# Will this change to a Trainium2 kernel pass its check?

The kernel runs 3 model parts in a row (olmo, olmoed, whisper) on the 8 cores of one Trainium2 chip. It is written with Tile and Bass and kept as a source tree under src/, which a build step joins into one file. The check builds it, runs it in the instruction-level simulator with the race detector on, and compares the outputs with a reference. The source before the change passes.

## The change

~~~diff
--- a/src/whisper/cross_kv.py
+++ b/src/whisper/cross_kv.py
@@ -22,43 +22,44 @@
             self.fill.emit(1)
         if self.tiles == t + 1:
             self.fill.flush()
-    def frames(self, half):
-        return slice(384 * half, 384 * half + 384)
+    def frames(self, part, parts):
+        n = KEYS // parts
+        return slice(n * part, n * (part + 1))
     def mem_tiles(self, t, half):
         k = self.k
-        at = f"k{(2 * t + half) % 3}" if t < 3 else f"S{t % 2}{'ab'[half]}"
+        at = f"k{(2 * t + half) % 3}" if t < 2 else f"S{t % 2}{'ab'[half]}"
         ps = k.bank(at, [128, 5, 128], BF, "memT_ps")
         transposes(k, ps, [k.mem_raw[t][:, 5 * half + i::KT] for i in range(5)])
         self.fill.flush()
         [copy] = copies(k, "DA"[half] if self.n_T >= PLAN["e0"] else "A")
         self.n_T += 1
         self.fill.later(copy, self.memT[:, 5 * half:5 * half + 5, 128 * t:128 * t + 128], ps[:])
-    def keys(self, half, i):
-        k, nc, frames = self.k, self.k.nc, self.frames(half)
+    def keys(self, third, i):
+        k, nc, frames = self.k, self.k.nc, self.frames(third, 3)
         if i == 0:
             self.fill.flush()
-            self.kp = [k.bank((("k0", "k1"), ("k2", "k1"))[half][p], name="k_ps") for p in range(2)]
+            self.kp = [k.bank((("k0", "k1"), ("k2", "k1"), ("k0", "k1"))[third][p], name="k_ps") for p in range(2)]
         for p, ps in enumerate(self.kp):
             weight = k.w_ck[:, i, 128 * p:128 * p + 128]
-            nc.tensor.matmul(ps[:, 0:384], weight, self.memT[:, i, frames], start=(i == 0), stop=(i == KT - 1))
+            nc.tensor.matmul(ps[:, 0:256], weight, self.memT[:, i, frames], start=(i == 0), stop=(i == KT - 1))
         if i == KT - 1:
-            if half == 0:
+            if third == 0:
                 vbias_columns(k, "t0")
             for p, ps in enumerate(self.kp):
-                self.fill.later(nc.scalar.activation, self.KTp[:, p, frames], ps[:, 0:384], AF.Identity, bias=k.vb[:, p:p + 1])
+                self.fill.later(nc.scalar.activation, self.KTp[:, p, frames], ps[:, 0:256], AF.Identity, bias=k.vb[:, p:p + 1])
     def last_head_keys(self, first, _):
         k, nc = self.k, self.k.nc
         if first == 0:
-            self.k4 = k.bank("k0", name="k4_ps")
+            self.k4 = k.bank("k2", name="k4_ps")
         for i in (first, first + 1):
             for half in range(2):
-                out, frames = self.k4[64 * half:64 * half + 64, 0:384], self.memT[:, i, self.frames(half)]
+                out, frames = self.k4[64 * half:64 * half + 64, 0:384], self.memT[:, i, self.frames(half, 2)]
                 nc.tensor.matmul(out, k.w_ck[:, i, 256:320], frames, start=(i == 0), stop=(i == KT - 1))
         if first == KT - 2:
             self.keys_done = True
             for half in range(2):
                 rows = slice(64 * half, 64 * half + 64)
-                dst = self.KTp[64:128, 2, self.frames(half)]
+                dst = self.KTp[64:128, 2, self.frames(half, 2)]
                 self.fill.later(nc.scalar.activation, dst, self.k4[rows, 0:384], AF.Identity, bias=k.vb[rows, 2:3])
     def values(self, t, part):
         k = self.k
--- a/src/whisper/loads.py
+++ b/src/whisper/loads.py
@@ -17,10 +17,11 @@
 def first_loads(k):
     k.maps("mem_raw")
     rows = row_parts(k, "b_k", "b_v", "b_q", "b_o", "b_cq", "b_co", "b_down")
-    return [audio(k, (0, 1), PLAN["piece"]), audio(k, (2, 3), PLAN["piece"]), Load(*gb_parts(k, "a"), *gb_parts(k, "cm"), *rows, *vbias_parts(k))]
+    first = [audio(k, (0, 1), PLAN["piece"]), weight(k, "w_ck", PLAN["piece"])]
+    return [*first, Load(*gb_parts(k, "a"), *gb_parts(k, "cm"), *rows, *vbias_parts(k))]
 def input_loads(k):
-    names = ("w_k", "w_v", "w_q", "w_ck")
-    return [*(weight(k, n) for n in names), audio(k, (4, 5)), Load(*out_parts(k, "w_o"))]
+    qkv = [weight(k, n) for n in ("w_k", "w_v", "w_q")]
+    return [*qkv, audio(k, (2, 3)), audio(k, (4, 5)), Load(*out_parts(k, "w_o"))]
 def query_loads(k):
     return [weight(k, "w_cq", PLAN["piece"])]
 def value_weight_loads(k):
--- a/src/whisper/plan.py
+++ b/src/whisper/plan.py
@@ -30,12 +30,12 @@
     reuse={"mixA": "mix", "down0": "mix", "x2": "x1", "rows": "x1", "down1": "mixB", "rows1": "outputs"},
 )
 PLAN = {
-    "ln_a": 8, "warm_a": 2, "qkvw": 4, "e3w": 14, "e4w": 17, "e5w": 2, "ln_m": 4,
-    "e0": 8, "e1": 10, "e2": 19, "ln_c": 1, "cq": 1, "per_pair": 2,
+    "ln_a": 5, "warm_a": 2, "qkvw": 4, "e3w": 14, "e4w": 17, "e5w": 2, "ln_m": 4,
+    "e0": 4, "keys": 10, "e1": 10, "e2": 23, "ln_c": 0, "cq": 1, "per_pair": 2,
     "rescale_at": 3,
     "piece": 1280,
-    "kv_order": "T00 T01 T10 T11 T20 T21 T30 T31 K00 T40 K01 T41 K02 K03 T50 K04 T51 K05 K06 K07 K08 K09 "
-                "K10 K11 K12 K13 K14 K15 K16 K17 K18 K19 H0 H2 H4 H6 H8 "
+    "kv_order": "T00 T01 T10 T11 K00 K01 K02 K03 K04 K05 K06 K07 K08 K09 T20 T21 T30 T31 T40 T41 T50 T51 "
+                "K10 K11 K12 K13 K14 K15 K16 K17 K18 K19 K20 K21 K22 K23 K24 K25 K26 K27 K28 K29 H0 H2 H4 H6 H8 "
                 "V00 V01 V10 V11 V20 V21 V30 V31 V40 V41 V50 V51",
     "v_evac": "AAADDD",
 }
--- a/src/whisper/stages.py
+++ b/src/whisper/stages.py
@@ -29,7 +29,9 @@
 def start(k):
     k.fill.emit(PLAN["e0"])
     k.fill.flush()
-    k.gb_a = gain_bias_evac(k, "a", gain_bias_rows(k, "a", "k0"), k.nc.scalar.copy)[0]
+    k.gb_a = gain_bias_evac(k, "a", gain_bias_rows(k, "a", "k2"), k.nc.scalar.copy)[0]
+    k.fill.emit(PLAN["keys"])
+    k.fill.flush()
 def first_norm(k, arrived):
     keep_warm_behind(k, PLAN["ln_a"], "S1", arrived)
     hT = ln_input(k)
--- a/src/whisper/vectors.py
+++ b/src/whisper/vectors.py
@@ -35,8 +35,8 @@
 def vbias_columns(k, at):
     ps = k.bank(at, [128, 20], BF, "vbT")
     k.nc.tensor.transpose(ps[:], k.vbias[:], k.c.ident[0:20, 0:20])
-    k.nc.vector.tensor_copy(k.tile("vb", [128, 8], F32, "const")[:], ps[:, 0:8])
-    k.nc.vector.tensor_copy(k.tile("bcv", [128, 12], area="const")[:], ps[:, 8:20])
+    k.nc.scalar.copy(k.tile("vb", [128, 8], F32, "const")[:], ps[:, 0:8])
+    k.nc.scalar.copy(k.tile("bcv", [128, 12], area="const")[:], ps[:, 8:20])
 def open_with_bias(k, ps, name):
     row_on_all(k, ps, k.row[name][:, 0:ps.free_size()], stop=False)
 
~~~

## Review

The diff moves the first third of the fill's key matmuls, K00 to K09, into start() and changes banks of the fill's units and the bank of gain_bias_rows for gb a, from k0 to k2; vbias_columns keeps t0. Which lines of src/ take or name banks, and who else uses those names?

~~~text
$ grep -rnE '\.bank\(|def bank|"(k[0-2]|t[0-9]|S[01][ab]?)"|vbias_columns|gain_bias_rows' src
src/olmoed/down.py:7:    ps_y = [k.bank(f"sums{n}", [T, HALF], name="ps_y") for n in range(2)]
src/olmoed/overflow.py:23:    ps = k.bank("sums0", [T, DT], name="ps_y")
src/whisper/cross_attn.py:12:    qps = k.bank("S0a", name="q_ps")
src/whisper/cross_attn.py:30:        S = {s: k.bank(f"S{s}", [128, 2, 512], name="sc_ps") for s in heads}
src/whisper/cross_attn.py:52:    ps = k.bank("t0", name="a_ps")
src/whisper/cross_attn.py:60:    ol = k.bank("k2", name="ol_ps")
src/whisper/cross_attn.py:63:        st = k.bank(("S0a", "S0b", "S1a", "S1b")[t % 4], name="st_ps")
src/whisper/cross_attn.py:108:    keep_warm(k, PLAN["e3w"], "S1")
src/whisper/cross_attn.py:109:    yps = k.bank("t0", name="y2_ps")
src/whisper/cross_attn.py:122:    keep_warm(k, PLAN["e4w"], "k0")
src/whisper/stages.py:13:from src.whisper.vectors import gain_bias_evac, gain_bias_rows
src/whisper/stages.py:32:    k.gb_a = gain_bias_evac(k, "a", gain_bias_rows(k, "a", "k0"), k.nc.scalar.copy)[0]
src/whisper/stages.py:34:    keep_warm_behind(k, PLAN["ln_a"], "S1", arrived)
src/whisper/stages.py:39:    keep_warm(k, PLAN["warm_a"], "S1")
src/whisper/stages.py:41:    keep_warm(k, PLAN["qkvw"], "S1", 256)
src/whisper/cross_kv.py:6:from src.whisper.vectors import vbias_columns
src/whisper/cross_kv.py:30:        ps = k.bank(at, [128, 5, 128], BF, "memT_ps")
src/whisper/cross_kv.py:40:            self.kp = [k.bank((("k0", "k1"), ("k2", "k1"))[half][p], name="k_ps") for p in range(2)]
src/whisper/cross_kv.py:46:                vbias_columns(k, "t0")
src/whisper/cross_kv.py:52:            self.k4 = k.bank("k0", name="k4_ps")
src/whisper/cross_kv.py:68:            self.vp = k.bank(f"k{self.n % 2}", name="v_ps")
src/whisper/mlp.py:10:    keep_warm(k, PLAN["e5w"], "k0")
src/whisper/mlp.py:11:    ps = k.bank("t0", name="sum_ps")
src/whisper/mlp.py:19:    U = [k.bank(at, name="up_ps") for at in ("k0", "k1", "k2", "t0")]
src/whisper/mlp.py:33:    for h, at in enumerate((("S0a", "S0b"), ("S1a", "S1b"))):
src/whisper/mlp.py:35:        sums = [k.bank(b, [128, 4, COLS // 2], name="dn_ps") for b in at]
src/whisper/plan.py:16:BANK = {"k0": 0, "k1": 1, "k2": 2, "t0": 3, "S0": 4, "S0a": 4, "S0b": 5, "S1": 6, "S1a": 6, "S1b": 7}
src/whisper/vectors.py:26:def gain_bias_rows(k, t, at):
src/whisper/vectors.py:28:    ps = k.bank(at, [128, KT, n], BF, "gbT_" + t)
src/whisper/vectors.py:35:def vbias_columns(k, at):
src/whisper/vectors.py:36:    ps = k.bank(at, [128, 20], BF, "vbT")
src/whisper/self_attn.py:7:from src.whisper.vectors import gain_bias_evac, gain_bias_rows, open_with_bias
src/whisper/self_attn.py:10:    k_ps, v_ps = k.bank("S0a", name="k_s_ps"), k.bank("S0b", name="v_s_ps")
src/whisper/self_attn.py:12:    q_ps = k.bank("t0", name="q_s_ps")
src/whisper/self_attn.py:39:    s_ps, t_ps = k.bank("S1a", name="sa_ps"), k.bank("S1b", name="st_s_ps")
src/whisper/self_attn.py:45:    gb = gain_bias_rows(k, "cm", "k1")
src/whisper/self_attn.py:59:    O, L = k.bank("S0a", [128, 3, HALF], name="o_s_ps"), k.bank("S0b", [128, 3, HALF], name="l_s_ps")
src/whisper/self_attn.py:74:    yps = k.bank("t0", name="y1_ps")
src/whisper/layernorm.py:18:    for (_, ks), at in zip(EVAC, ("S0a", "S1a", "S0b", "S1b")):
src/whisper/layernorm.py:19:        ps = k.bank(at, [128, len(ks), T], BF, f"tr_{tag}{at}")
(70 lines in all)
~~~

The grep listed the bank takers, with k1 taken by gain_bias_rows at self_attn.py line 45 while the fill also takes k1. What does cross_kv.py hold in whole: fill order, waits, evacuation and bank takes?

~~~text
$ cat -n src/whisper/cross_kv.py | sed -n '1,80p'
1	from src.common.isa import AF, BF
2	from src.common.order import apart
3	from src.common.products import contract, copies, transposes
4	from src.whisper.config import GH, KEYS, KT
5	from src.whisper.plan import PLAN
6	from src.whisper.vectors import vbias_columns
7	class CrossKV:
8	    def __init__(self, k):
9	        self.k, self.fill, self.n, self.n_T, self.keys_done, self.tiles = k, k.fill, 0, 0, False, 0
10	        self.memT = k.tile("memT", [128, KT, KEYS], area="later", at=44)
11	        self.KTp = k.tile("KTp", [128, 3, KEYS], area="later", at=59)
12	        k.nc.gpsimd.memset(self.KTp[0:64, 2, :], 0.0)
13	        unit = {"T": self.mem_tiles, "K": self.keys, "H": self.last_head_keys, "V": self.values}
14	        for what in PLAN["kv_order"].split():
15	            self.fill.add(unit[what[0]], int(what[1]), int(what[2:] or 0))
16	    def need_keys(self):
17	        while not self.keys_done:
18	            self.fill.emit(1)
19	        self.fill.flush()
20	    def need_values(self, t):
21	        while self.tiles <= t:
22	            self.fill.emit(1)
23	        if self.tiles == t + 1:
24	            self.fill.flush()
25	    def frames(self, half):
26	        return slice(384 * half, 384 * half + 384)
27	    def mem_tiles(self, t, half):
28	        k = self.k
29	        at = f"k{(2 * t + half) % 3}" if t < 3 else f"S{t % 2}{'ab'[half]}"
30	        ps = k.bank(at, [128, 5, 128], BF, "memT_ps")
31	        transposes(k, ps, [k.mem_raw[t][:, 5 * half + i::KT] for i in range(5)])
32	        self.fill.flush()
33	        [copy] = copies(k, "DA"[half] if self.n_T >= PLAN["e0"] else "A")
34	        self.n_T += 1
35	        self.fill.later(copy, self.memT[:, 5 * half:5 * half + 5, 128 * t:128 * t + 128], ps[:])
36	    def keys(self, half, i):
37	        k, nc, frames = self.k, self.k.nc, self.frames(half)
38	        if i == 0:
39	            self.fill.flush()
40	            self.kp = [k.bank((("k0", "k1"), ("k2", "k1"))[half][p], name="k_ps") for p in range(2)]
41	        for p, ps in enumerate(self.kp):
42	            weight = k.w_ck[:, i, 128 * p:128 * p + 128]
43	            nc.tensor.matmul(ps[:, 0:384], weight, self.memT[:, i, frames], start=(i == 0), stop=(i == KT - 1))
44	        if i == KT - 1:
45	            if half == 0:
46	                vbias_columns(k, "t0")
47	            for p, ps in enumerate(self.kp):
48	                self.fill.later(nc.scalar.activation, self.KTp[:, p, frames], ps[:, 0:384], AF.Identity, bias=k.vb[:, p:p + 1])
49	    def last_head_keys(self, first, _):
50	        k, nc = self.k, self.k.nc
51	        if first == 0:
52	            self.k4 = k.bank("k0", name="k4_ps")
53	        for i in (first, first + 1):
54	            for half in range(2):
55	                out, frames = self.k4[64 * half:64 * half + 64, 0:384], self.memT[:, i, self.frames(half)]
56	                nc.tensor.matmul(out, k.w_ck[:, i, 256:320], frames, start=(i == 0), stop=(i == KT - 1))
57	        if first == KT - 2:
58	            self.keys_done = True
59	            for half in range(2):
60	                rows = slice(64 * half, 64 * half + 64)
61	                dst = self.KTp[64:128, 2, self.frames(half)]
62	                self.fill.later(nc.scalar.activation, dst, self.k4[rows, 0:384], AF.Identity, bias=k.vb[rows, 2:3])
63	    def values(self, t, part):
64	        k = self.k
65	        if part == 0:
66	            self.fill.flush()
67	            self.n += 1
68	            self.vp = k.bank(f"k{self.n % 2}", name="v_ps")
69	        ps, steps = self.vp, range(5 * part, 5 * part + 5)
70	        contract(k, ps[:, 0:320], lambda i: self.memT[:, i, 128 * t:128 * t + 128], lambda i: k.w_cv[:, i, :], steps, part == 0, part == 1)
71	        if part == 1:
72	            self.tiles += 1
73	            [copy] = copies(k, PLAN["v_evac"][t])
74	            self.fill.later(self.store_values, copy, t, ps)
75	    def store_values(self, copy, t, ps):
76	        evac = copy(self.k.Vaug[:, t, :, 0:64], ps[:, 0:320].rearrange("p (h d) -> p h d", h=GH))
77	        apart(self.k, evac, self.k.ones_fill[t], "values and ones are alternating columns, which Tile takes as one span")
~~~

The grep listed stages.py lines 32 to 41 as the start, the first norm and the warm-up calls. What order do the stages emit the fill in, and where does the fill flush in stages.py?

~~~text
$ cat -n src/whisper/stages.py | sed -n '1,78p'
1	from src.common.order import Fill
2	from src.common.place import Side
3	from src.common.products import keep_warm, keep_warm_behind
4	from src.whisper.config import HALF, T
5	from src.whisper.cross_attn import cross_attention, cross_maxima, cross_output, cross_queries
6	from src.whisper.cross_kv import CrossKV
7	from src.whisper.layernorm import ln_gathered, ln_input
8	from src.whisper.loads import down_loads, query_loads, value_loads, value_weight_loads
9	from src.whisper.masks import build_perm, copy_x_own, finish_masks
10	from src.whisper.mlp import mlp
11	from src.whisper.plan import PHASE, PLAN
12	from src.whisper.self_attn import project_qkv, self_attention, self_output
13	from src.whisper.vectors import gain_bias_evac, gain_bias_rows
14	def receive_buffers(k):
15	    shared = PHASE.tiles(k)
16	    for t, n in ((k.recs_f, 3), (k.recmA, 1), (k.recmB, 2)):
17	        k.nc.gpsimd.memset(t[:, 8 * n * HALF:], 0.0)
18	    k.recs = k.recs_f[:, 0:24 * HALF].rearrange("p (r c) -> p r c", r=8)
19	    k.recd = (k.recd0[:], k.recd1[:])
20	    return shared
21	def prepare(k):
22	    k.maps("gates")
23	    k.side = Side(k, "const")
24	    build_perm(k)
25	    finish_masks(k)
26	def prepare_keys(k):
27	    k.fill = Fill()
28	    k.kv = CrossKV(k)
29	def start(k):
30	    k.fill.emit(PLAN["e0"])
31	    k.fill.flush()
32	    k.gb_a = gain_bias_evac(k, "a", gain_bias_rows(k, "a", "k0"), k.nc.scalar.copy)[0]
33	def first_norm(k, arrived):
34	    keep_warm_behind(k, PLAN["ln_a"], "S1", arrived)
35	    hT = ln_input(k)
36	    copy_x_own(k)
37	    return hT
38	def self_attention_half(k, hT):
39	    keep_warm(k, PLAN["warm_a"], "S1")
40	    qkv = project_qkv(k, hT)
41	    keep_warm(k, PLAN["qkvw"], "S1", 256)
42	    self_attention(k, *qkv)
43	    k.stream(query_loads(k), behind=k.ex.let_go(k.mix[0:1, 0, 0:1]))
44	    k.nc.gpsimd.memset(k.recf[:, 1:], 0.0)
45	    k.fill.emit(PLAN["e1"])
46	    sent = self_output(k)
47	    k.stream(value_weight_loads(k), behind=sent)
48	    k.fill.emit(PLAN["e2"])
49	def cross_attention_half(k):
50	    hT = ln_gathered(k, k.rec1, k.gb_c, k.perm[:], "c")
51	    k.stream(value_loads(k), behind=k.gates["ln_c"])
52	    cross_queries(k, hT)
53	    diag = cross_maxima(k)
54	    k.stream(down_loads(k), behind=k.gates["maxima"])
55	    cross_attention(k, diag)
56	    cross_output(k)
57	def last_norm(k):
58	    k.hT_m = ln_gathered(k, k.rec2, k.gb_m, k.c.ident[0:T, 0:T], "m")
59	def last_product(k):
60	    mlp(k, k.hT_m)
~~~

cross_kv.py places memT at 44 and KTp at 59 of area later, and K09 now writes KTp inside start (stages.py line 29 on), before first_norm and self_attention; the old one wrote it after line 45. Which tiles does plan.py place in the areas, and with what reuse?

~~~text
$ cat -n src/whisper/plan.py | sed -n '1,45p'
1	from src.common.arena import Span
2	from src.common.exchange import Phase
3	from src.common.isa import F32
4	from src.whisper.config import COLS, GH, HALF, PAD, T
5	AREAS = {
6	    "early": Span("mid", 0, 64),
7	    "later": Span("low"),
8	    "act": Span("turn", 12),
9	    "act_m": Span("turn", 0, 8),
10	    "x": Span("turn", 8, 4),
11	    "const": Span("rest", 4, 4),
12	    "act_c": Span("rest", 8, 14),
13	    "recv": Span("rest", 23.75),
14	}
15	EARLY = ("w_k", "w_v", "w_q", "w_ck", "w_cq", "w_o")
16	BANK = {"k0": 0, "k1": 1, "k2": 2, "t0": 3, "S0": 4, "S0a": 4, "S0b": 5, "S1": 6, "S1a": 6, "S1b": 7}
17	PHASE = Phase(
18	    "recv",
19	    {
20	        **{name: ([128, n * (8 * HALF + PAD)],) for name, n in (("recs_f", 3), ("recmA", 1), ("recmB", 2))},
21	        "rec1": ([T, 8, 86], F32),
22	        "mrec": ([T, GH], F32),
23	        "orec": ([128, GH, HALF],),
24	        "rec2": ([T, 8, 86], F32),
25	        "recd0": ([T, 8, COLS // 2],),
26	        "recd1": ([T, 8, COLS // 2],),
27	        "recf": ([T, 8, COLS],),
28	    },
29	    sets=("mix", "x1", "maxima", "outputs", "mixB"),
30	    reuse={"mixA": "mix", "down0": "mix", "x2": "x1", "rows": "x1", "down1": "mixB", "rows1": "outputs"},
31	)
32	PLAN = {
33	    "ln_a": 8, "warm_a": 2, "qkvw": 4, "e3w": 14, "e4w": 17, "e5w": 2, "ln_m": 4,
34	    "e0": 8, "e1": 10, "e2": 19, "ln_c": 1, "cq": 1, "per_pair": 2,
35	    "rescale_at": 3,
36	    "piece": 1280,
37	    "kv_order": "T00 T01 T10 T11 T20 T21 T30 T31 K00 T40 K01 T41 K02 K03 T50 K04 T51 K05 K06 K07 K08 K09 "
38	                "K10 K11 K12 K13 K14 K15 K16 K17 K18 K19 H0 H2 H4 H6 H8 "
39	                "V00 V01 V10 V11 V20 V21 V30 V31 V40 V41 V50 V51",
40	    "v_evac": "AAADDD",
41	}
~~~

stages.py shows start, first_norm and self_attention_half in that order, with e1 and e2 emitted after self_attention. The area of memT and KTp is set by a placement in arena code; how does a tile get its offset there, and what guards an overlap?

~~~text
$ cat -n src/common/arena.py | sed -n '1,75p'
1	from itertools import combinations, cycle
2	from typing import NamedTuple
3	from concourse import mybir
4	from src.common.isa import BF, F32, PSUM
5	KIB = 1024
6	ZONES = {"low": (0, 64), "mid": (64, 32), "high": (96, 32), "turn": (128, 32), "const": (160, 8), "rest": (168, 39.75)}
7	BANK_BYTES = 2048
8	class Span(NamedTuple):
9	    zone: str
10	    lo: float = 0
11	    size: float | None = None
12	    over: tuple = ()
13	    def range(self):
14	        start, whole = ZONES[self.zone]
15	        first = int((start + self.lo) * KIB)
16	        return first, first + int((whole - self.lo if self.size is None else self.size) * KIB)
17	def check_areas(layer, spans):
18	    for m, n in combinations(spans, 2):
19	        (a, b), (c, d) = spans[m].range(), spans[n].range()
20	        assert b <= c or d <= a or m in spans[n].over or n in spans[m].over, f"{layer}: areas {m} and {n} share bytes"
21	class Area:
22	    def __init__(self, pool, name, span):
23	        self.pool, self.name, self.places = pool, name, {}
24	        self.lo, self.hi = span.range()
25	        self.next = self.lo
26	    def tile(self, name, shape, dtype=BF, at=None):
27	        size = mybir.dt.size(dtype)
28	        for n in shape[1:]:
29	            size *= n
30	        size = -(-size // 32) * 32
31	        if at is not None:
32	            offset = self.lo + int(at * KIB)
33	        else:
34	            offset, room = self.places.setdefault(name, (self.next, size))
35	            assert size <= room, f"{name}: the first tile of this name was smaller"
36	            self.next = max(self.next, offset + room)
37	        assert self.lo <= offset and offset + size <= self.hi, f"{name}: area {self.name} is {offset + size - self.hi} bytes too small"
38	        return self.pool.tile(shape, dtype, name=name, tag=f"{name}_{offset}", offset=offset)
39	class Arena:
40	    def __init__(self, tc, stack):
41	        self.sbuf = stack.enter_context(tc.tile_pool(name="arena", bufs=1))
42	        self.psum = stack.enter_context(tc.tile_pool(name="banks", bufs=1, space=PSUM))
43	    def areas(self, layer, spans):
44	        check_areas(layer, spans)
45	        return {name: Area(self.sbuf, f"{layer}.{name}", span) for name, span in spans.items()}
46	    def bank(self, i, shape, dtype=F32, name="ps"):
47	        return self.psum.tile(shape, dtype, name=f"{name}_b{i}", tag=f"{name}_b{i}", offset=BANK_BYTES * i)
48	class Banks:
49	    def __init__(self, arena, names, turn):
50	        self.arena, self.names, self.turn = arena, names, cycle(turn)
51	    def tile(self, at, shape, dtype=F32, name="ps"):
52	        return self.arena.bank(self.names.get(at, at), shape, dtype, name)
53	    def next(self, shape, dtype=F32):
54	        return self.arena.bank(next(self.turn), shape, dtype)
~~~

arena.py line 32 fixes memT at 44 KiB and KTp at 59 KiB of low, and line 17 compares areas alone, not tiles of one area. The diff also reorders loads.py, so which tiles and orders does each load use, and what else lies in later?

~~~text
$ cat -n src/whisper/loads.py | sed -n '1,62p'
1	from src.common.stream import Load, by_partition, weight_load
2	from src.whisper.config import COLS, D, HID, KT
3	from src.whisper.plan import EARLY, PLAN
4	from src.whisper.vectors import gb_parts, row_parts, vbias_parts
5	def weight(k, name, piece=None):
6	    return weight_load(k, name, "early" if name in EARLY else "later", piece)
7	def audio(k, tiles, piece=None):
8	    for t in tiles:
9	        k.mem_raw[t] = k.tile(f"mem_raw{t}", [128, D], area="early")
10	    return Load(*((k.mem_raw[t], k.ins["mem"][128 * t:128 * t + 128, :]) for t in tiles), piece=piece)
11	def out_parts(k, name):
12	    src = k.ins[name][:, :].rearrange("(g c) n -> c g n", g=4)
13	    t = k.tile(name, [128, 4, 3, COLS], area="early" if name in EARLY else "later")
14	    k.nc.gpsimd.memset(t[64:128, :, 2, :], 0.0)
15	    cuts = ((t[:, :, 0, :], 0, 128), (t[:, :, 1, :], 128, 256), (t[0:64, :, 2, :], 256, 320))
16	    return [(t, out, src[lo:hi, :, :]) for out, lo, hi in cuts]
17	def first_loads(k):
18	    k.maps("mem_raw")
19	    rows = row_parts(k, "b_k", "b_v", "b_q", "b_o", "b_cq", "b_co", "b_down")
20	    return [audio(k, (0, 1), PLAN["piece"]), audio(k, (2, 3), PLAN["piece"]), Load(*gb_parts(k, "a"), *gb_parts(k, "cm"), *rows, *vbias_parts(k))]
21	def input_loads(k):
22	    names = ("w_k", "w_v", "w_q", "w_ck")
23	    return [*(weight(k, n) for n in names), audio(k, (4, 5)), Load(*out_parts(k, "w_o"))]
24	def query_loads(k):
25	    return [weight(k, "w_cq", PLAN["piece"])]
26	def value_weight_loads(k):
27	    return [weight(k, "w_cv")]
28	def value_loads(k):
29	    t, src = k.tile("w_up", [128, KT, HID], area="later"), by_partition(k.ins["w_up"])
30	    up = [(t, t[:, i:i + 2, :], src[:, i:i + 2, :]) for i in range(0, KT, 2)]
31	    return [Load(*up, *out_parts(k, "w_co"))]
32	def down_loads(k):
33	    k.w_down = [k.tile(f"w_down{j}", [128, D], area="later") for j in range(5)]
34	    return [Load(*((t, k.ins["w_down"][128 * j:128 * j + 128, :]) for j, t in enumerate(k.w_down)))]
~~~

cross_kv.py lines 19 to 35 rest on fill.emit, fill.flush and fill.later, and stages.py line 1 takes Fill from order.py. In what order do queued evacuations come out, and what do emit and flush bind?

~~~text
$ cat -n src/common/order.py | sed -n '1,60p'
1	from concourse import mybir
2	class Pipeline:
3	    def __init__(self, k, name, *hops):
4	        self.sems = {h: k.tc.alloc_semaphore(f"{name}_{h}") for h in hops}
5	        self.count, self.done = dict.fromkeys(hops, 0), {}
6	        self.section = k.tc.tile_critical(name=name, done=self.done)
7	    def __enter__(self):
8	        self.section.__enter__()
9	        return self
10	    def __exit__(self, *error):
11	        for hop, n in self.count.items():
12	            self.done.setdefault((self.sems[hop], n), [])
13	        return self.section.__exit__(*error)
14	    def signal(self, hop, instruction, tiles=()):
15	        instruction.then_inc(self.sems[hop], 1)
16	        self.count[hop] += 1
17	        if tiles:
18	            self.done[self.sems[hop], self.count[hop]] = list(tiles)
19	    def wait(self, engine, hop, count=None):
20	        engine.wait_ge(self.sems[hop], self.count[hop] if count is None else count)
21	class Fill:
22	    def __init__(self):
23	        self.units, self.late = [], []
24	    def add(self, fn, *args):
25	        self.units.append((fn, args))
26	    def emit(self, n):
27	        for _ in range(min(n, len(self.units))):
28	            fn, args = self.units.pop(0)
29	            fn(*args)
30	    def drain(self):
31	        self.emit(len(self.units))
32	        self.flush()
33	    def later(self, fn, *args, **how):
34	        self.late.append((fn, args, how))
35	    def flush(self):
36	        while self.late:
37	            fn, args, how = self.late.pop(0)
38	            fn(*args, **how)
39	def follow(tc, later, earlier, why):
40	    sync = mybir.DependencyInfo(mybir.DependencyClass.Sync, mybir.DependencyReason.DATA)
41	    tc.add_manual_dep(later, earlier.ins.name, sync, reason=why)
42	def apart(k, a, b, why):
43	    k.tc.declare_no_dep(a.ins, b.ins, reason=why)
~~~

The first grep put gain_bias_rows at self_attn.py line 45 on k1 and S1a, S1b at line 39; the diff moves the T20 to T31 units behind that, where T40 to T51 already were. Which banks and evacuations are live there, and in what order do Tensor and Scalar run them?

~~~text
$ cat -n src/whisper/self_attn.py | sed -n '1,80p'
1	from src.common.exchange import GATHER
2	from src.common.isa import ALU, F32, bcast_lead, bcast_mid
3	from src.common.products import contract
4	from src.common.softmax import exponents, inverse_ln, row_max
5	from src.whisper.config import COLS, GH, HALF, KT, PAIR_AT, T
6	from src.whisper.layernorm import residual_payload, split_residual
7	from src.whisper.vectors import gain_bias_evac, gain_bias_rows, open_with_bias
8	def project_qkv(k, hTs):
9	    nc, (flat, hT) = k.nc, hTs
10	    k_ps, v_ps = k.bank("S0a", name="k_s_ps"), k.bank("S0b", name="v_s_ps")
11	    pk = k_ps[:, 0:3 * T].rearrange("p (a t) -> p a t", a=3)
12	    q_ps = k.bank("t0", name="q_s_ps")
13	    pq = q_ps[:, 0:3 * HALF].rearrange("p (a t) -> p a t", a=3)
14	    def proj(ps, n, w, t):
15	        for p, at in enumerate(PAIR_AT):
16	            nc.tensor.matmul(ps[:, p, :], k.row[n][:, at:at + 128], k.c.ones[0:1, 0:t], start=True, stop=False)
17	            contract(k, ps[:, p, :], lambda i: w[:, i, at:at + 128], lambda i: hT[:, i, 0:t], range(KT), first=False)
18	    kT = k.tile("kT", [128, 3, T], area="act")
19	    v = k.tile("v", [T, GH + 1, 64], area="act")
20	    nc.gpsimd.memset(v[:, GH, :], 0.0)
21	    proj(pk, "b_k", k.w_k, T)
22	    nc.scalar.copy(kT[:], pk[:])
23	    open_with_bias(k, v_ps[:, 0:320], "b_v")
24	    contract(k, v_ps[:, 0:320], lambda i: flat[:, T * i:T * i + 128], lambda i: k.w_v[:, i, :], range(KT), first=False)
25	    nc.scalar.copy(v[:, 0:GH, :], v_ps[0:T, 0:320].rearrange("t (h d) -> t h d", h=GH))
26	    proj(pq, "b_q", k.w_q, HALF)
27	    nc.vector.tensor_scalar(k.QBs[64:128, :, 1, :], pq[64:128, :, :], 0.125, None, ALU.mult)
28	    nc.scalar.mul(k.QBs[0:64, 0:2, 0, :], pq[0:64, 0:2, :], 0.125)
29	    return kT, v
30	def diagonals(k, ident, x, name):
31	    n = x.shape[0]
32	    d = k.tile(name, [n, GH, n], area="act")
33	    k.nc.vector.tensor_tensor(d[:], bcast_lead(ident, GH), bcast_mid(x[:], n), ALU.mult)
34	    return d
35	def head_at(h):
36	    return (h // 2, h % 2) if h < 4 else (2, 1)
37	def self_attention(k, kT, v):
38	    nc, QB, ident, ones = k.nc, k.QBs, k.c.ident, k.c.ones
39	    s_ps, t_ps = k.bank("S1a", name="sa_ps"), k.bank("S1b", name="st_s_ps")
40	    s5 = s_ps[0:HALF, 0:GH * T].rearrange("q (h k) -> q h k", h=GH)
41	    nc.tensor.matmul(s5[:], ident[0:HALF, 0:HALF], bcast_lead(k.maskq[:], GH), start=True, stop=False)
42	    for h in range(GH):
43	        p, s = head_at(h)
44	        nc.tensor.matmul(s5[:, h, :], QB[:, p, s, :], kT[:, p, :], start=False, stop=(h == GH - 1))
45	    gb = gain_bias_rows(k, "cm", "k1")
46	    nm = k.tile("nm_s", [HALF, GH], F32, "const")
47	    row_max(k, nm[:], s5[:])
48	    diag = diagonals(k, ident[0:HALF, 0:HALF], nm, "diag_s")
49	    k.gb_c, k.gb_m = gain_bias_evac(k, "cm", gb)
50	    tq = GH * HALF
51	    t5 = t_ps[0:T, 0:tq]
52	    nc.tensor.matmul(t5.rearrange("k (h q) -> k h q", h=GH), ident[0:T, 0:T], bcast_lead(k.maskk[:], GH), start=True, stop=False)
53	    for p in range(3):
54	        q = QB[:, p, p // 2:, :].rearrange("d s t -> d (s t)")
55	        nc.tensor.matmul(t5[:, 2 * HALF * p:min(2 * HALF * (p + 1), tq)], kT[:, p, :], q, start=False, stop=False)
56	    nc.tensor.matmul(t5, ones[0:HALF, 0:T], diag[:].rearrange("q h t -> q (h t)"), start=False, stop=True)
57	    pT = k.tile("pT_s", [T, GH, HALF], area="act")
58	    exponents(k, pT[:], t5.rearrange("k (h q) -> k h q", h=GH))
59	    O, L = k.bank("S0a", [128, 3, HALF], name="o_s_ps"), k.bank("S0b", [128, 3, HALF], name="l_s_ps")
60	    def per_head(dst, src):
61	        for h in range(GH):
62	            lo, n = 64 * (h % 2), (1 if h < 4 else 2)
63	            nc.tensor.matmul(dst[lo:lo + 64 * n, h // 2, :], src(h, n), pT[:, h, :], start=True, stop=True)
64	    rl = k.tile("rl_s", [128, 3, HALF], F32, "act")
65	    per_head(L, lambda h, n: ones[0:T, 0:64 * n])
66	    inverse = inverse_ln(k, rl[:], L[:])
67	    next(inverse)
68	    per_head(O, lambda h, n: v[:, h:h + n, :].rearrange("t h d -> t (h d)"))
69	    next(inverse)
70	    k.gates["mix"] = nc.vector.tensor_tensor(k.mix[:].rearrange("p t b -> p b t"), O[:], rl[:], ALU.mult)
71	    k.ex.swap(k.recs, k.mix[:].rearrange("p t b -> p (t b)"), "mix", repeat=GATHER)
72	def self_output(k):
73	    nc = k.nc
74	    yps = k.bank("t0", name="y1_ps")
75	    y, at = yps[:, 0:COLS], [(g, b) for g in range(4) for b in range(3)]
76	    open_with_bias(k, y, "b_o")
77	    nc.tensor.matmul(y, k.c.ident[0:T, :], k.x_own[:], start=False, stop=False)
78	    mixT = lambda i: k.recs_f[:, 288 * at[i][0] + at[i][1]:288 * at[i][0] + at[i][1] + 3 * 127 + 1:3]
79	    contract(k, y, mixT, lambda i: k.w_o[:, *at[i], :], range(len(at)), first=False)
80	    pay = residual_payload(k, yps[0:T, 0:COLS], "1")
~~~

order.py lines 26 to 37 emit units and evacuations in program order, and the banks in self_attn.py are taken behind start, whose K09 flush empties k0 and k1. Open: when first_loads and start run, what is live in mid and low then, and who reads vb, bcv and ln_c?

~~~text
$ grep -rnE 'first_loads|input_loads|prepare_keys|stages\.start|start\(k|\.start\(|def stream|weight_load|class Load|tile_critical|Pipeline\(|PLAN\[.ln_c|PLAN\[f|bcv|k\.vb\b|keep_warm_behind|Span\("(mid|low|high)"' src
src/olmoed/experts.py:12:    with Pipeline(k, "gather", "filled", "emptied") as p:
src/olmoed/plan.py:7:    "low": Span("low"),
src/olmoed/plan.py:8:    "mid": Span("mid"),
src/olmoed/plan.py:9:    "attn": Span("high"),
src/olmoed/plan.py:10:    "high": Span("high", over=("attn",)),
src/olmoed/plan.py:12:    "early": Span("mid", 0, 16, over=("mid",)),
src/olmoed/plan.py:17:    "over_a": Span("mid", 0, 20, over=("mid", "early")),
src/olmoed/plan.py:18:    "over_c": Span("mid", 20, 8, over=("mid",)),
src/whisper/cross_attn.py:112:    bias = lambda i: k.bcv[:, 4 * at[i][1] + at[i][0]:4 * at[i][1] + at[i][0] + 1].to_broadcast([128, 128])
src/whisper/stages.py:3:from src.common.products import keep_warm, keep_warm_behind
src/whisper/stages.py:8:from src.whisper.loads import down_loads, query_loads, value_loads, value_weight_loads
src/whisper/stages.py:26:def prepare_keys(k):
src/whisper/stages.py:29:def start(k):
src/whisper/stages.py:34:    keep_warm_behind(k, PLAN["ln_a"], "S1", arrived)
src/whisper/stages.py:47:    k.stream(value_weight_loads(k), behind=sent)
src/whisper/cross_kv.py:48:                self.fill.later(nc.scalar.activation, self.KTp[:, p, frames], ps[:, 0:384], AF.Identity, bias=k.vb[:, p:p + 1])
src/whisper/cross_kv.py:62:                self.fill.later(nc.scalar.activation, dst, self.k4[rows, 0:384], AF.Identity, bias=k.vb[rows, 2:3])
src/whisper/mlp.py:29:        nc.scalar.activation(hid[:, T * j:T * j + T], ups, AF.Gelu_apprx_tanh, bias=k.vb[:, 3 + j:4 + j])
src/whisper/plan.py:6:    "early": Span("mid", 0, 64),
src/whisper/plan.py:7:    "later": Span("low"),
src/whisper/vectors.py:39:    k.nc.vector.tensor_copy(k.tile("bcv", [128, 12], area="const")[:], ps[:, 8:20])
src/whisper/layernorm.py:23:        k.fill.emit(PLAN["ln_c"])
src/whisper/loads.py:1:from src.common.stream import Load, by_partition, weight_load
src/whisper/loads.py:6:    return weight_load(k, name, "early" if name in EARLY else "later", piece)
src/whisper/loads.py:17:def first_loads(k):
src/whisper/loads.py:21:def input_loads(k):
src/whisper/loads.py:26:def value_weight_loads(k):
src/schedule.py:27:        olmo_stages.start(olmo)
src/schedule.py:59:        whisper.stream(whisper_loads.first_loads(whisper))
src/schedule.py:63:        inputs = whisper_loads.input_loads(whisper)
src/schedule.py:64:        whisper_stages.prepare_keys(whisper)
src/schedule.py:67:        whisper_stages.start(whisper)
src/common/products.py:34:def keep_warm_behind(k, n, bank, arrived):
src/common/stream.py:4:class Load:
src/common/stream.py:15:def weight_load(k, name, area, piece=None):
src/common/stream.py:25:        with self.tc.tile_critical(name=name, done=done) as section:
src/common/order.py:6:        self.section = k.tc.tile_critical(name=name, done=self.done)
src/olmo/stages.py:13:from src.olmo.loads import ffn_loads, first_loads, load_own_rows, o_loads
src/olmo/stages.py:17:def start(k):
src/olmo/stages.py:21:    first_loads(k)
(48 lines in all)
~~~

The grep put first_loads at schedule.py line 59, input_loads at 63, prepare_keys at 64 and start at 67; it did not show who is live in mid and low. What runs before and between lines 59 and 67, and behind which gates do the loads go?

~~~text
$ cat -n src/schedule.py | sed -n '22,100p'
22	    sums = run_olmo(olmo, olmoed, whisper)
23	    run_olmoed(olmo, olmoed, whisper, sums)
24	    run_whisper(olmo, olmoed, whisper)
25	def run_olmo(olmo, olmoed, whisper):
26	    with olmo.ex.phase(olmo_plan.PHASE, [*olmo_plan.PHASE.tiles(olmo), olmoed.x]):
27	        olmo_stages.start(olmo)
28	        olmo_stages.queries_keys_values(olmo)
29	        olmo_stages.attention(olmo)
30	        olmo_stages.output_projection(olmo)
31	        olmoed_constants(olmoed)
32	        heads = olmoed_loads.attention_loads(olmoed)
33	        olmoed.stream([olmoed_loads.small_load(olmoed), *heads[:5]])
34	        olmo_stages.hidden(olmo)
35	        sent = olmo_stages.first_sums(olmo)
36	        olmoed.stream(heads[5:6], behind=sent)
37	        sent = olmo_stages.first_rows(olmo, olmoed.x)
38	        olmoed.stream(heads[6:] + olmoed_loads.expert_loads(olmoed), behind=sent)
39	        olmoed_plan.receive(olmoed, olmo)
40	        olmoed_stages.prepare(olmoed)
41	        olmoed_stages.attention(olmoed)
42	        olmoed_stages.partial_rows(olmoed)
43	        olmoed_stages.routing(olmoed)
44	        olmoed.stream(olmoed_loads.late_expert_loads(olmoed))
45	        olmoed_stages.finished_rows(olmoed)
46	        olmo_stages.last_rows(olmo)
47	        olmoed.stream(olmoed_loads.down_loads(olmoed, range(5)))
48	        masks_on_pool(whisper)
49	        sums = olmoed_plan.SUMS.tiles(olmoed)
50	        olmoed.nc.gpsimd.memset(olmoed.halves[TEXT:, 1:], 0.0)
51	        olmoed_stages.experts(olmoed)
52	        whisper_stages.prepare(whisper)
53	    return sums
54	def run_olmoed(olmo, olmoed, whisper, sums):
55	    overflow(olmoed)
56	    keep_warm(olmoed, 6, "warm")
57	    with olmoed.ex.phase(olmoed_plan.SUMS, sums):
58	        vector_tiles(whisper)
59	        whisper.stream(whisper_loads.first_loads(whisper))
60	        down(olmoed)
61	        sums_to_all(olmoed, olmoed.y, olmoed.halves, TEXT)
62	        fills_on_pool(whisper)
63	        inputs = whisper_loads.input_loads(whisper)
64	        whisper_stages.prepare_keys(whisper)
65	        sent = olmoed.ex.let_go(olmoed.y[0:1, 0:1])
66	        whisper.stream(inputs, behind=sent)
67	        whisper_stages.start(whisper)
68	        whisper.tile("x", [P, D], area="x")
69	        add_halves(olmoed, olmoed.halves, whisper.x, range(3), slice(0, TEXT))
70	        sums_to_rank0(olmoed, olmoed.y, olmoed.halves, TEXT)
71	def run_whisper(olmo, olmoed, whisper):
72	    with whisper.ex.phase(whisper_plan.PHASE, [*whisper_stages.receive_buffers(whisper), olmo.mix_all0]):
73	        hT = whisper_stages.first_norm(whisper, olmoed.halves[0:TEXT, 0])
74	        add_halves(olmoed, olmoed.halves, whisper.x, (3,), slice(0, TEXT))
75	        add_halves(olmoed, olmoed.halves, whisper.x, range(4), slice(TEXT, P))
76	        whisper_stages.self_attention_half(whisper, hT)
77	        whisper_stages.cross_attention_half(whisper)
78	        whisper.ex.to_rank0(olmo.out_all, "rows1")
79	        whisper_stages.last_norm(whisper)
80	        stores = [
81	            store(olmo, olmo.out[0:P, :], olmoed.x[:], whisper.nc.sync),
82	            store_slots(olmo, olmo.out[P:, :], olmo.out_all, whisper.nc.sync),
83	            store(olmoed, olmoed.out[:, :], whisper.x[:], whisper.nc.sync),
84	        ]
85	        follow(whisper.tc, stores[0].ins, whisper.gates["ln_m"], "stores behind an exchange")
86	        whisper_stages.last_product(whisper)
87	    store(whisper, whisper.out[:, :], whisper.recf[:].rearrange("t r c -> t (r c)"), whisper.nc.sync)
~~~

The grep put Load, weight_load and a tile_critical at stream.py lines 4, 15 and 25. The diff passes w_ck in pieces and shifts mem_raw2 behind it, so how does the stream spread loads over queues, and which semaphores and tile guards does it set?

~~~text
$ cat -n src/common/stream.py | sed -n '1,75p'
1	from src.common.isa import P
2	from src.common.order import follow
3	LANES = 8
4	class Load:
5	    def __init__(self, *parts, piece=None, queue=None):
6	        self.parts = [(p[0], p[0][:], p[1]) if len(p) == 2 else p for p in parts]
7	        self.how = {"max_dma_last_dim": piece} if piece else {}
8	        self.queue = queue
9	    def tiles(self):
10	        return list({id(t): t for t, _, _ in self.parts}.values())
11	def as_row(vector):
12	    return vector[:].unsqueeze(0)
13	def by_partition(weight):
14	    return weight[:, :].rearrange("(p k) n -> p k n", p=P)
15	def weight_load(k, name, area, piece=None):
16	    src = by_partition(k.ins[name])
17	    return Load((k.tile(name, list(src.shape), area=area), src), piece=piece)
18	class Stream:
19	    def __init__(self, tc):
20	        self.tc, self.nc, self.count = tc, tc.nc, 0
21	        self.lanes = [tc.alloc_semaphore(f"lane{n}") for n in range(LANES)]
22	    def __call__(self, loads, *, behind=None, depth=LANES, name="loads"):
23	        done, issued = {}, {}
24	        gate = behind if isinstance(behind, tuple) else None
25	        with self.tc.tile_critical(name=name, done=done) as section:
26	            for n, load in enumerate(loads):
27	                queue = load.queue or self.nc.sync
28	                if gate is not None and n == 0:
29	                    queue.wait_ge(*gate)
30	                if self.count >= depth:
31	                    before = self.lanes[(self.count - depth) % LANES]
32	                    queue.wait_ge(before, issued.get(before.num, 0))
33	                lane = self.lanes[self.count % LANES]
34	                for _, out, src in load.parts:
35	                    queue.dma_start(out=out, in_=src, **load.how).then_inc(lane, 16)
36	                issued[lane.num] = issued.get(lane.num, 0) + 16 * len(load.parts)
37	                done[lane, issued[lane.num]] = load.tiles()
38	                self.count += 1
39	        if behind is not gate:
40	            follow(self.tc, section, behind, "loads behind an exchange")
41	    def now(self, out, in_, queue):
42	        return queue.dma_start(out=out, in_=in_)
~~~

schedule.py lines 59 to 67 put first_loads ahead of down(olmoed); w_ck now follows mem_raw0 and mem_raw1 in early, from the byte where mem_raw2 used to start. Do any olmoed tiles that down still reads lie in mid, or do tiles of rest meet whisper's const, which vb and bcv now enter earlier?

~~~text
$ grep -rnE 'Span\(|area=|at=|weight_load\(|"(mid|low|high|early|over_a|over_c|const)"|def .*load|w_down|PHASE|SUMS' src/olmoed
src/olmoed/stages.py:18:    k.tile("st", [T, 2], F32, "early")
src/olmoed/down.py:10:    dns = [k.tile(f"dn{n}", [128, DT], area="late") for n in range(2)]
src/olmoed/down.py:34:    k.tile("y", [T, DT], area="late")
src/olmoed/down.py:39:    rows = k.tile("last_rows", [128, 4, 128], area="tail", at=0)
src/olmoed/down.py:46:    out = k.tile("last_by_token", [128, 4, T], area="tail", at=1)
src/olmoed/experts.py:10:    k.hT = [k.tile(f"hT{n}", [128, 4, XC * CAP], area="late") for n in range(4)]
src/olmoed/experts.py:24:    sum_squares(k, k.rstd2[:], k.x2, k.tile("sq_junk2", [T, D], area="late", at=8)[:])
src/olmoed/experts.py:27:    nc.scalar.copy(out=k.tile("x2_cols", [T, DT], area="cols")[:], in_=k.x2[:, of_member(k, DT, TEAM)])
src/olmoed/experts.py:46:    act, hid = k.tile("act", [128, F], F32, "late"), k.tile("hid", [128, F], area="late")
src/olmoed/experts.py:54:    k.tile("hidT", [128, 4, 128], area="late")
src/olmoed/routing.py:6:    mask = k.tile("mask", [T, n], area="early")
src/olmoed/routing.py:13:    take = k.tile("take_all", [T, n, CAP], area="early")
src/olmoed/routing.py:16:    nc.vector.tensor_copy(out=k.tile("take", [T, XC * CAP], area="slots")[:], in_=own)
src/olmoed/routing.py:20:    put, blocks = k.tile("put", [128, TEAM, T], area="slots"), [flat[:, r * 128 : (r + 1) * 128] for r in range(TEAM)]
src/olmoed/routing.py:24:    mask = k.tile("count_mask", [16, 8 * X], area="early")
src/olmoed/routing.py:30:    count = k.tile("count", [1, X], F32, "early")
src/olmoed/config.py:23:        "w_down": ("core_a", None, ("core_b", "hbm")),
src/olmoed/overflow.py:12:    k.tile("over", [T, DT], area="slots")
src/olmoed/overflow.py:20:    stage = [k.tile(f"over_w{i}", [128, 8, F], area="over_a") for i in range(2)]
src/olmoed/overflow.py:21:    team = k.tile("over_team", [128, TEAM, 4, T], area="over_a")
src/olmoed/overflow.py:27:            k.ex.swap(k.over_every[:], hidT[:].rearrange("p k t -> p (k t)"), "over", repeat=GATHER)
src/olmoed/overflow.py:33:            k.stream.now(w, by_partition(k.ins["w_down"][XC * r + e]), k.nc.scalar)
src/olmoed/overflow.py:39:    hT = k.tile("over_hT", [128, KT, T], area="over_b")
src/olmoed/overflow.py:46:    sum_squares(k, rstd[:], k.x2, k.tile("over_junk", [T, D], area="over_b")[:])
src/olmoed/overflow.py:62:    act, hid = k.tile("over_act", [T, F], F32, "over_b"), k.tile("over_hid", [T, F], area="over_b")
src/olmoed/overflow.py:67:    hidT = k.tile("over_hidT", [128, 4, T], area="over_b")
src/olmoed/constants.py:8:    diagonal(g, k.tile("half_ident", [128, 128], area="const")[:], 0.5)
src/olmoed/constants.py:9:    triangle(g, k.tile("before", [128, 128], area="const")[:], 1.0, 0.0, lower=False, strict=True)
src/olmoed/constants.py:11:        k.tile("iota", [128, CAP], F32, "const")[:], pattern=[[1, CAP]], base=0, channel_multiplier=0,
src/olmoed/constants.py:14:    selector(g, k.tile("statsel", [2 * CORES, 2], F32, "const")[:], 2, fill=1.0 / D)
src/olmoed/constants.py:15:    g.tensor_copy(k.tile("all_k", [2 * CORES, T], F32, "const")[:], k.statsel[:, 1:2].to_broadcast([2 * CORES, T]))
src/olmoed/constants.py:16:    g.memset(k.tile("rowsel", [128, TR, STEP], area="const")[:], 0.0)
src/olmoed/constants.py:20:    g.memset(k.tile("own", [128, TR, STEP], area="const")[:], 0.0)
src/olmoed/constants.py:26:    k.nc.vector.tensor_copy(out=k.tile("ga", [128, KT], F32, "const")[:], in_=ps[:].rearrange("p h f -> p (h f)"))
src/olmoed/constants.py:30:    k.nc.vector.tensor_copy(out=k.tile("gm", [128, KT], F32, "const")[:], in_=ps[:].rearrange("p b f -> p (b f)"))
src/olmoed/constants.py:34:    every = k.tile("gates_all", [T, X], F32, "early")
src/olmoed/plan.py:7:    "low": Span("low"),
src/olmoed/plan.py:8:    "mid": Span("mid"),
src/olmoed/plan.py:9:    "attn": Span("high"),
src/olmoed/plan.py:10:    "high": Span("high", over=("attn",)),
(98 lines in all)
~~~

The grep did not place olmoed's w_down or the late and tail areas, so bytes of mid past mem_raw0 and mem_raw1 against down stay open, as does const against rest. In the lines read, each earlier evacuation of k0, k1 and k2 is emitted before the next take of that bank. What does the check return?

## Verdict

1. The change runs K00 to K09 inside start, loads w_ck in first_loads, splits keys into thirds and moves T20 to T31 behind self_attention, where T40 to T51 already were.
2. Counts: start emits 4 then 10 units; e1 emits 8 T and 2 K, e2 emits 8 K, 10 K and 5 H. A third is 256 frames, so K0 needs tiles 0 and 1, both flushed into memT.
3. Banks: gain_bias_rows takes k2 after the flush in start; K0 takes k0 and k1, and the flush after PLAN keys emits their reads before q_s_ps takes t0 (self_attn.py 12) and gb cm takes k1 (line 45). That gb is evacuated at line 49, before K10 takes k2 and k1. K20 flushes first (cross_kv.py 39), so k4 on k2 follows K1's read; V00 flushes before k1.
4. S banks: T20 to T51 follow line 70, the read of O, in emission order; each T unit flushes the one before.
5. vb is written by Scalar copies before the activations that use it are emitted (order.py 33 to 37).
6. Streams: three and six loads as before, so the lane turn is unchanged; K0 needs none of the loads behind sent.
7. Open: w_ck enters mid before down(olmoed), beyond the first two mem_raw tiles, and const against olmoed's tiles. No line read closes these; a clash is judged less likely. Outcome: the check likely passes.

Forecast: passes.

## The check

~~~text
tile_stack_olmo_olmoed_whisper.py: 49 modules, 2313 lines
Relative error of output 0 in the simulator: 4.606e-03
Relative error of output 1 in the simulator: 5.827e-03
Relative error of output 2 in the simulator: 6.940e-03
1 passed
~~~

## What the pass rests on

The check passed, so the outcome hung on orders such as the second flush in start, which emits K0's reads of k0 and k1 before gb cm takes k1. When a tile is taken at an offset that an older tile still uses, what does Tile wait for, according to docs?

~~~text
$ grep -rnE 'release|overlap|slot' docs
(library or docs, not printed)
~~~

Whether a later read of a replaced bank ends as a scheduler deadlock or a bad read depends on how Tile releases tiles. Which lines of tile.py in lib/concourse deal with offset placement, release and a wait for a slot?

~~~text
$ grep -rnE 'release|offset|slot|potentially conflicting' lib/concourse/tile.py
(library or docs, not printed)
~~~

docs/SKILL.md line 167 names fixed offsets for tiles that are never live together, and tile.py lines 89 to 95 speak of slots seeded before scheduling; neither shows what a late read of a replaced tile does. Which lib files describe tiles at an explicit offset and a read after another tile took the bytes?

~~~text
$ grep -rnE 'explicit offset|offset: int|offset=N|same offset|overlapping tile|releases? (the )?(older|earlier|previous|overlap)|use.after.release|released tile|stale tile' lib/concourse
(library or docs, not printed)
~~~

The grep pointed to tile_rust.pyi line 128, where offset is a parameter of a tile, but did not show the rule. What does that stub say of when a tile placed at an offset releases its bytes to the next, and of a later use of the older one?

~~~text
$ cat -n lib/concourse/tile_rust.pyi | sed -n '105,184p'
(library or docs, not printed)
~~~

The stub at tile_rust.pyi line 128 gives the parameter and no rule on release; does the full row at docs/SKILL.md line 167 say how the scheduler orders work on tiles placed at an offset?

~~~text
$ cat -n docs/SKILL.md | sed -n '160,172p'
(library or docs, not printed)
~~~

docs/SKILL.md line 167 points to the sections on manual schedule, tile offsets and pool reuse waits of programming-models/02-tile.md, so the release rule stays unread. This patch takes away the second flush in start, leaving K0's activations queued until the flush at T20 in e1. Does the check fail, and with a slot deadlock or a bad read?

The second flush in start guards bank k1: it emits K0's two activations, which read k0 and k1 into KTp, before gain_bias_rows takes k1 for gb cm at self_attn.py line 45. Without it they stay in Fill.late until mem_tiles flushes at T20 in e1, after gb cm was written to k1 and read. The later read then concerns a bank handed on: either gb cm waits for a reader traced behind it, likely a slot deadlock in Tile's scheduler, or the read finds gb cm's bytes.

~~~diff
--- a/src/whisper/stages.py
+++ b/src/whisper/stages.py
@@ -31,7 +31,6 @@
     k.fill.flush()
     k.gb_a = gain_bias_evac(k, "a", gain_bias_rows(k, "a", "k2"), k.nc.scalar.copy)[0]
     k.fill.emit(PLAN["keys"])
-    k.fill.flush()
 def first_norm(k, arrived):
     keep_warm_behind(k, PLAN["ln_a"], "S1", arrived)
     hT = ln_input(k)
~~~

The build likely fails: Tile's scheduler should report a deadlock on a tile slot, gb cm's bank 1 waiting for the release of k_ps, whose activation is traced later. Less likely is a bad read in the simulator.

~~~text
tile_stack_olmo_olmoed_whisper.py: 49 modules, 2312 lines
E   concourse.bass_interp.DeadlockException: Deadlock detected!
E   Tile gbT_cm_b1_3403 (needed by I-3404, InstMatmult from src/common/products.py:17) is waiting for a slot of tag 'gbT_cm_b1' (without tag= or offset=, a tile's tag is its name) of pool 'banks' (bufs=1); live tiles on the bytes of that tag's free slots: k_ps_b1_3072.
E   If tiles on the same bytes must be live at the same time, give one of them other bytes, for example with offset= or a larger ring window.
Core 0 deadlocked waiting for tile slot gbT_cm_b1_3403 (space=PSUM, bytes=262144, tag=Some("gbT_cm_b1_banks_98")) in I-3404
(cores stuck: [0]; every core's waits and its program are in check.log)
1 failed
~~~

## Why

In src/whisper/stages.py, start emits K00 to K09 and then flushes the fill again. That flush emits K0's two activations, which read k0 and k1, before gain_bias_rows takes k1 for gb cm at src/whisper/self_attn.py line 45. With only that flush removed, Tile's scheduler stopped the build: gbT_cm_b1 waited for a slot while k_ps was live on its bytes. The runs do not isolate the other edits: w_ck's earlier load, the Scalar copies into vb and bcv, or T20 to T31 moved into e1. To carry away: in the source before the change and in the changed version, which both passed, the fill's reads of k1 queued up to gb cm's take of that bank were emitted before it; the version that left K0's reads queued past that take failed.

Read before the verdict: src/whisper/cross_kv.py:1-80, src/whisper/stages.py:1-78, src/whisper/plan.py:1-45, src/common/arena.py:1-75, src/whisper/loads.py:1-62, src/common/order.py:1-60, src/whisper/self_attn.py:1-80, src/schedule.py:22-100, src/common/stream.py:1-75.
